# Will this change to a Trainium2 kernel pass its check?

The kernel runs 3 model parts in a row (pythia, phi, minicpm) on the 8 cores of one Trainium2 chip. It is written with Tile and Bass and kept as a source tree under src/, which a build step joins into one file. The check builds it, runs it in the instruction-level simulator with the race detector on, and compares the outputs with a reference. The source before the change passes.

## The change

~~~diff
--- a/src/common/arena.py
+++ b/src/common/arena.py
@@ -1,7 +1,7 @@
 from math import prod
 from src.common.base import BANK_BYTES, BF16, F32, PSUM
 ALIGN = 32
-RETRIES = 12
+RETRIES = 30
 SIZE = {BF16: 2, F32: 4}
 class Spec:
     def __init__(self, name, shape, dtype, born, dies, copies):
@@ -39,6 +39,9 @@
         lambda s: -s.family * (s.last - s.first + 1),
         lambda s: -s.bytes * (s.last - s.first + 1),
         lambda s: (s.first, s.last, -s.family),
+        lambda s: (-s.last, -s.family),
+        lambda s: (s.first, -s.bytes),
+        lambda s: (-s.family * (s.last - s.first + 2), s.first),
     )
     plans = []
     for order in orders:
--- a/src/common/handover.py
+++ b/src/common/handover.py
@@ -12,8 +12,8 @@
 def collect(k, i):
     landing, y = k.landing[i], k.y[i]
     k.exchange.to_root(f"out{i}", landing, lambda rank: [(landing[:, rank * NL : (rank + 1) * NL], y[:])])
-    k.stream.store(out_rows(k, i)[:, 0:NL], y[:])
-    k.stream.store(out_rows(k, i)[:, NL:], landing[:, NL:])
+    k.stream.store(out_rows(k, i)[:, 0:NL], y[:], late=True)
+    k.stream.store(out_rows(k, i)[:, NL:], landing[:, NL:], late=True)
 def deliver(k, slot, landing, pieces):
     k.exchange.to_root_at_once(slot, landing, pieces)
     for half, engine in enumerate((k.sp, k.act)):
--- a/src/common/layer.py
+++ b/src/common/layer.py
@@ -13,7 +13,7 @@
         self.exchange = Exchange(tc)
         self.pipes = [tc.alloc_semaphore(f"pipe_{what}") for what in ("filled", "emptied")]
     def close(self):
-        self.stream.flush()
+        self.stream.flush(late=True)
         self.arena.close()
 class Layer:
     def __init__(self, program, name, ins, out):
--- a/src/common/stream.py
+++ b/src/common/stream.py
@@ -5,7 +5,7 @@
         self.tiles, self.pieces, self.row = tiles if isinstance(tiles, list) else [tiles], pieces, row
 class Stream:
     def __init__(self, tc):
-        self.tc, self.nc, self.turn, self.stores = tc, tc.nc, 0, []
+        self.tc, self.nc, self.turn, self.stores, self.late = tc, tc.nc, 0, [], []
         self.sems = [tc.alloc_semaphore(f"bulk{n}") for n in range(RING)]
         self.row_sems = [tc.alloc_semaphore(f"rows{n}") for n in range(2)]
         self.ranks = {}
@@ -24,10 +24,10 @@
                 done.setdefault((self.sems[n], counts[n]), []).extend(load.tiles)
                 self.turn += 1
         self.flush()
-    def flush(self):
-        for out, in_ in self.stores:
+    def flush(self, late=False):
+        for out, in_ in [*self.stores, *(self.late if late else [])]:
             self.store_now(self.nc.sync, out, in_)
-        self.stores = []
+        self.stores, self.late = [], [] if late else self.late
     def piece(self, out, in_, engine=None):
         return (engine or self.nc.sync).dma_start(out=out, in_=in_)
     def rows(self, name, tiles, pieces):
@@ -40,8 +40,8 @@
         if id(engine) not in self.ranks:
             self.ranks[id(engine)] = engine.partition_id()
         return self.ranks[id(engine)]
-    def store(self, out, in_):
-        self.stores.append((out, in_))
+    def store(self, out, in_, late=False):
+        (self.late if late else self.stores).append((out, in_))
     def store_now(self, engine, out, in_):
         return engine.dma_start(out=out, in_=in_, cond=self.rank(engine) == 0)
 
--- a/src/minicpm/loads.py
+++ b/src/minicpm/loads.py
@@ -3,7 +3,7 @@
 from src.common.transpose import as_row, load_columns
 from src.common.weights import model_slices
 from src.minicpm.config import C, KT_F, ROW_COS, ROW_GC, ROW_SIN, WD_CUTS, WQ_CUTS
-FRONT_ROW, CACHE_ROW, GATE_ROW, DOWN_ROW = 1024, 1024, 2048, 1280
+FRONT_ROW, CACHE_ROW, GATE_ROW, DOWN_ROW = 1024, 1024, 4000, 2560
 def load_small(k):
     load_columns(k, k.gat, "g_a")
     rows = k.rows
@@ -28,6 +28,7 @@
     w_uk = Load(k.wuk, (k.wuk[:], k.ins["w_uk"].rearrange("(p k) h e -> p k (h e)", p=P)))
     w_kv = Load(k.wkv, (k.wkv[:], model_slices(k.ins["w_kv"], 0, 20)))
     k.stream.run("front", [w_q[0], w_uk, w_kv, *w_q[1:]])
+    k.stream.flush(late=True)
 def load_cache(k, after):
     loads = [_rot(k, 0), _latents(k, 0), _latents(k, 1), _rot(k, 1), _latents(k, 2), _latents(k, 3)]
     w_uv = Load(k.wuv, (k.wuv[:], k.ins["w_uv"].rearrange("(p k) h e -> p k h e", p=P)), row=CACHE_ROW)
@@ -35,7 +36,11 @@
 def load_main(k, after):
     src = k.ins["w_o"].rearrange("(j q c) n -> q j (c n)", j=4, c=5)
     w_o = Load(k.wo, (k.wo[:].rearrange("p j c n -> p j (c n)"), src))
-    k.stream.run("main", [w_o, *k.wg.loads(k.ins["w_gate"], k.ins["w_up"], row=GATE_ROW)], after)
+    gate_up = k.wg.loads(k.ins["w_gate"], k.ins["w_up"])
+    for load in gate_up[2:]:
+        load.row = GATE_ROW
+    k.stream.run("main", [w_o, *gate_up], after)
+    k.stream.flush(late=True)
 def load_down(k):
     loads = [Load(k.wdr, (k.wdr[:], k.ins["w_down"][KT_F * P :, :]))]
     tiles = k.ins["w_down"][0 : KT_F * P, :].rearrange("(p t) n -> p t n", p=P)
--- a/src/minicpm/mix.py
+++ b/src/minicpm/mix.py
@@ -55,5 +55,5 @@
             cols = k.part[:, t::10] if t < 10 else k.part[:, t : t + 10 * (B - 1) + 1 - 10 : 10]
             by_hand(k, out[h][0 : cols.shape[1], n, :], cols, k.s4[:], start=n == 0)
     copy(k, "v", k.x2s[0:31, 0:10], out[0][0:31])
-    return copy(k, "a", k.x2s[0:31, 10:20], out[1][0:31])
+    copy(k, "a", k.x2s[0:31, 10:20], out[1][0:31])
 
--- a/src/minicpm/plan.py
+++ b/src/minicpm/plan.py
@@ -59,7 +59,7 @@
     live("mix", "mix", mixrow=[P, 640], mixt=[P, 5, 4, B], x2s=[B, KD, B])
     live("mix", "ffn", part=[P, NL])
     live("mix", "ffn", F32, gz=[P, 224])
-    live("ffn", "ffn", wdr=[REM, D], wd=WD_CUTS.tiles(D), wdl=[[P, D // 2]] * 2)
+    live("mix", "ffn", wdr=[REM, D], wd=WD_CUTS.tiles(D), wdl=[[P, D // 2]] * 2)
     live("ffn", "ffn", h2t=[P, KD, B], sq2=[P, KD, B], psend=[P, N_CORES, NB], sqs=[P, B], hid=[P, 224])
     live("ffn", "ffn", hidt=[P, KT_F, B], hidr=[REM, B], fin=[P, NB])
     live("ffn", "ffn", F32, r2=[P, 1])
--- a/src/minicpm/weave.py
+++ b/src/minicpm/weave.py
@@ -108,6 +108,7 @@
     new_context(k, 1)
     normalize_context(k, 1)
 def mix(k):
+    load_down(k)
     apply_w_uv(k)
     idle(k, "before_fetch")
     send_mix(k)
@@ -117,10 +118,9 @@
     open_w_o(k)
     transpose_mix(k)
     apply_w_o(k)
-    k.x2_ready = transpose_x2(k)
+    transpose_x2(k)
     send_x2(k)
 def ffn(k):
-    load_down(k)
     residual(k)
     idle(k, "x2")
     square_x2(k)
--- a/src/pythia/down.py
+++ b/src/pythia/down.py
@@ -22,6 +22,7 @@
         if i < NT - 1:
             finish(k, following, i)
     k.exchange.settle()
+    k.stream.flush()
 def finish(k, following, i=NT - 1):
     sum_up(k, i, k.bsum[:], k.xres[:, i], engine=k.pool if i == NT - 1 else k.dve)
     if i in k.landing:
~~~

## Review

The change moves stores to a late list, moves load_down from ffn to mix, and no longer sets x2_ready. This look is to find out how Stream issues loads, semaphores and stores.

~~~text
$ cat -n src/common/stream.py | sed -n '1,60p'
1	from src.common.order import hold
2	RING = 12
3	class Load:
4	    def __init__(self, tiles, *pieces, row=None):
5	        self.tiles, self.pieces, self.row = tiles if isinstance(tiles, list) else [tiles], pieces, row
6	class Stream:
7	    def __init__(self, tc):
8	        self.tc, self.nc, self.turn, self.stores = tc, tc.nc, 0, []
9	        self.sems = [tc.alloc_semaphore(f"bulk{n}") for n in range(RING)]
10	        self.row_sems = [tc.alloc_semaphore(f"rows{n}") for n in range(2)]
11	        self.ranks = {}
12	    def run(self, name, loads, after=None):
13	        sp, done, counts = self.nc.sync, {}, [0] * RING
14	        with self.tc.tile_critical(name=name, done=done):
15	            if after is not None:
16	                hold(self.tc, self.tc.active_crit_inst, after, "stream gate")
17	            for load in loads:
18	                n = self.turn % RING
19	                if counts[n]:
20	                    sp.wait_ge(self.sems[n], counts[n])
21	                for out, in_ in load.pieces:
22	                    sp.dma_start(out=out, in_=in_, max_dma_last_dim=load.row).then_inc(self.sems[n], 16)
23	                counts[n] += 16 * len(load.pieces)
24	                done.setdefault((self.sems[n], counts[n]), []).extend(load.tiles)
25	                self.turn += 1
26	        self.flush()
27	    def flush(self):
28	        for out, in_ in self.stores:
29	            self.store_now(self.nc.sync, out, in_)
30	        self.stores = []
31	    def piece(self, out, in_, engine=None):
32	        return (engine or self.nc.sync).dma_start(out=out, in_=in_)
33	    def rows(self, name, tiles, pieces):
34	        sem = self.row_sems[0]
35	        self.row_sems.reverse()
36	        with self.tc.tile_critical(name=name, done={(sem, 16 * len(pieces)): tiles}):
37	            for out, in_ in pieces:
38	                self.nc.scalar.dma_start(out=out, in_=in_).then_inc(sem, 16)
39	    def rank(self, engine):
40	        if id(engine) not in self.ranks:
41	            self.ranks[id(engine)] = engine.partition_id()
42	        return self.ranks[id(engine)]
43	    def store(self, out, in_):
44	        self.stores.append((out, in_))
45	    def store_now(self, engine, out, in_):
46	        return engine.dma_start(out=out, in_=in_, cond=self.rank(engine) == 0)
~~~

Stream.run places all loads of a name in one tile_critical on sync, counts each of the 12 semaphores from zero per run, then flushes the stores. This look is to find out the lifetimes in the minicpm plan, including which tiles are live in the steps mix and ffn, where wdr, wd and wdl now start one step earlier.

~~~text
$ cat -n src/minicpm/plan.py | sed -n '1,80p'
1	from types import SimpleNamespace
2	from src.common.arena import Lives
3	from src.common.base import D, F32, KD, N_CORES, NL, P
4	from src.minicpm.config import (
5	    B, BL, C, FL, H, HE, HL, HQ, KT_F, KV, NB, REM, ROT, ROW, ROW_END, ST, WD_CUTS, WG_CUTS, WQ_CUTS,
6	)
7	AT = SimpleNamespace(
8	    turned_x=(0, 1), queries=6, rows=5, rms=7, w_uk=(3, 4), new=2, absorbed=(0, 1), rope=7,
9	    rot=(0, 5), early_keys=(((2, 3), (4, 5)), ((0, 1), (2, 3))), new_rows=(6, 7),
10	    received=(4, 0, 1), scores=((0, 1, 2, 3), (4, 5, 6, 7)), late_keys=((4, 5), (6, 7)), new_columns=7, new_scores=7,
11	    weights=(((0, 1), (2, 3)), ((1, 3), (4, 5), (1, 3))), context=(0, 2), inverse=(2, 6),
12	    mixed=(0, 1, 2), turned_mix=(7, 0, 1, 3, 4), w_o=(2, 6), turned_x2=(3, 4),
13	    gate_up=5, squares=7, turned_hid=(0, 1, 3, 4), shares=(2, 7, 0), out=6,
14	)
15	IDLE = dict(
16	    front=(7, 2), rope_keys=(6, 2), latents=(0, 1), queries=(2, 4), received=(2, 1), keys_2a=(6, 1), keys_2b=(4, 1),
17	    keys_3a=(6, 1), tail=(3, 1), context=(2, 1), before_fetch=(5, 10), mix=(2, 14), x2=(0, 16), activation=(2, 4),
18	    hid=(2, 1), shares=(0, 6),
19	)
20	def plan():
21	    live = Lives("minicpm")
22	    live.banks(ps=range(8))
23	    live("phi.qk", "ffn", x=[B, D])
24	    live("phi.qk", "keys", kvrecv=[B, KV])
25	    live("phi.qk", "attention", qrecv=[B, HL * ROW])
26	    live("phi.qk", "mix", mrecv=[P, 640])
27	    live("phi.qk", "ffn", x2t=[P, KD, B], precv=[P, N_CORES, NB])
28	    live("phi.out", "mix", xs=[B, NL])
29	    live("phi.qk", "query", wq=[[P, (b - a) * 480 + 32] for a, b in WQ_CUTS.cuts], gat=[P, 1, KD], rows=[1, ROW_END])
30	    live("phi.qk", "query", wkv=[P, KD, KV], wuk=[P, 2, HL * HE])
31	    live("phi.out", "keys", rot=[[P, 32, ROT]] * 2)
32	    live("phi.out", "mix", wuv=[P, 2, H, HE])
33	    live("query", "mix", wo=[P, 4, 5, NL])
34	    live("query", "ffn", wg=WG_CUTS.tiles(FL, 2))
35	    live("phi.out", "attention", lat=[[P, ST, C]] * BL)
36	    live("head", "head", sqjunk=[B, D])
37	    live("head", "query", xt=[P, KD, B])
38	    live("head", "query", F32, ssum=[B, 1], ra=[B, 1], rab=[B, HQ])
39	    live("head", "keys", F32, cm=[B, KV])
40	    live("head", "attention", qe=[P, 2, BL, 64], qr=[P, BL, 64])
41	    live("head", "attention", F32, identf=[P, P])
42	    live("query", "query", wukt=[HE, HL, 2, P], qt=[HQ, HL * B])
43	    live("query", "keys", qsend=[B, HL * ROW], kvsend=[B, KV])
44	    live("query", "query", rope=[P, ROT], sel4=[B, BL])
45	    live("query", "query", F32, rat=[HQ, B], cs=[P, 2], nsin=[P, 1], m7=[B, 2])
46	    live("query", "keys", sel=[B, BL, 64])
47	    live("query", "keys", F32, mask=[B, N_CORES], sm=[B, ROT])
48	    live("query", "attention", idp=[P, 2, H], gcb=[P, C])
49	    live("keys", "keys", F32, nrow=[B, KV], nturn=[B, ROT])
50	    live("keys", "keys", dexp=[B, N_CORES, KV], junk=[P, C])
51	    live("keys", "attention", F32, ssq=[P, 2], rst=[P, 2])
52	    live("keys", "attention", nlat=[P, 2, C + ROT], rott=[P, BL * 4, P])
53	    live("keys", "attention", copies=3, kt=[P, ST, P, 2])
54	    live("keys", "ffn", gmt=[P, 1, KD], s4=[P, B])
55	    live("attention", "attention", ncol=[P, 2, 6], pm=[P, 8, P, 2], ptw=[[P, 2, 8, H, 2]] * 2, dg=[[P, 2, H]] * 2)
56	    live("attention", "attention", F32, snew=[P, 2], mx=[[P, 4]] * 2, m4=[[P, 1]] * 2, nb=[[P, 1]] * 2)
57	    live("attention", "attention", F32, sums=[[P, 5]] * 2, total=[[P, 1]] * 2, rs=[[P, 1]] * 2, rsb=[[P, 2, H]] * 2)
58	    live("attention", "mix", ctxt=[P, 2, BL, H])
59	    live("mix", "mix", mixrow=[P, 640], mixt=[P, 5, 4, B], x2s=[B, KD, B])
60	    live("mix", "ffn", part=[P, NL])
61	    live("mix", "ffn", F32, gz=[P, 224])
62	    live("ffn", "ffn", wdr=[REM, D], wd=WD_CUTS.tiles(D), wdl=[[P, D // 2]] * 2)
63	    live("ffn", "ffn", h2t=[P, KD, B], sq2=[P, KD, B], psend=[P, N_CORES, NB], sqs=[P, B], hid=[P, 224])
64	    live("ffn", "ffn", hidt=[P, KT_F, B], hidr=[REM, B], fin=[P, NB])
65	    live("ffn", "ffn", F32, r2=[P, 1])
66	    return live
~~~

This look is to find out what the arena does with tiles whose stage ended, since late stores still refer to such tiles.

~~~text
$ cat -n src/common/arena.py | sed -n '78,135p'
78	    def serve(self, layer, name):
79	        self.layers.setdefault(name, []).append(layer)
80	    def enter(self, stage):
81	        self.now += 1
82	        assert self.stages[self.now] == stage, f"{stage} where {self.stages[self.now]} is due"
83	        for name, (specs, wrap) in self.tiles.items():
84	            plan, attribute = name.split(".")
85	            if specs[0].copies > 1:
86	                continue
87	            if specs[0].last == self.now - 1:
88	                for layer in self.layers[plan]:
89	                    delattr(layer, attribute)
90	            if specs[0].first == self.now:
91	                tile = wrap([self.place(s) for s in specs])
92	                for layer in self.layers[plan]:
93	                    setattr(layer, attribute, tile)
94	    def close(self):
95	        assert self.now == len(self.stages) - 1, f"ends in {self.stages[self.now]}"
96	    def place(self, spec):
97	        assert spec.first <= self.now <= spec.last, f"{spec.name} in {self.stages[self.now]}"
98	        at = spec.at + spec.taken % spec.copies * spec.stride
99	        spec.taken += 1
100	        return self.sbuf.tile(spec.shape, spec.dtype, name=spec.name, offset=at)
101	    def fresh(self, name):
102	        return self.place(self.tiles[name][0][0])
103	    def bank(self, name, shape, dtype):
104	        turn = self.turns[name]
105	        turn.append(turn.pop(0))
106	        return self.psum.tile(shape, dtype, name=f"{name.replace('.', '_')}_b{turn[-1]}", offset=turn[-1] * BANK_BYTES)
~~~

This look is to find out the stage list, and where the front and cache loads are issued among the phi stages.

~~~text
$ cat -n src/schedule.py | sed -n '1,80p'
1	from src.common.exchange import block
2	from src.minicpm import loads as minicpm_loads
3	from src.minicpm import queries as minicpm_queries
4	from src.minicpm import weave as minicpm_weave
5	from src.phi import down as phi_down
6	from src.phi import loads as phi_loads
7	from src.phi import weave as phi_weave
8	from src.pythia import down as pythia_down
9	from src.pythia import head as pythia_head
10	from src.pythia import loads as pythia_loads
11	from src.pythia import up as pythia_up
12	from src.pythia import weave as pythia_weave
13	STAGES = (
14	    "pythia.head", "pythia.pass_two", "pythia.attend", "pythia.up", "pythia.down", "pythia.sums",
15	    "phi.head", "phi.up", "phi.qk", "phi.v", "phi.down", "phi.out",
16	    "minicpm.head", "minicpm.query", "minicpm.keys", "minicpm.attention", "minicpm.mix", "minicpm.ffn",
17	)
18	def run(arena, pythia, phi, minicpm):
19	    def stage(name, trace, *args):
20	        arena.enter(name)
21	        return trace(*args)
22	    stage("pythia.head", pythia_head.head, pythia)
23	    stage("pythia.pass_two", pythia_weave.pass_two, pythia)
24	    stage("pythia.attend", pythia_weave.attend, pythia)
25	    stage("pythia.up", pythia_up.up, pythia)
26	    stage("pythia.down", pythia_loads.load_residual, pythia)
27	    phi_loads.load_up(phi)
28	    pythia_down.down(pythia)
29	    with block(pythia, pythia_down.traffic(pythia, phi), alternate=True):
30	        stage("pythia.sums", pythia_down.sums, pythia, phi)
31	        stage("phi.head", phi_weave.head, phi)
32	        pythia_down.finish(pythia, phi)
33	    stage("phi.up", phi_weave.up, phi)
34	    arena.enter("phi.qk")
35	    with block(phi, phi_down.traffic(phi, minicpm), minicpm_queries.traffic(minicpm)):
36	        phi_weave.qk(phi)
37	        minicpm_loads.load_small(minicpm)
38	        minicpm_loads.load_front(minicpm)
39	        stage("phi.v", phi_weave.v, phi)
40	        stage("phi.down", phi_weave.down, phi)
41	        arrived = stage("phi.out", phi_weave.out, phi, minicpm)
42	        minicpm_loads.load_cache(minicpm, arrived)
43	        phi.exchange.settle()
44	        stage("minicpm.head", minicpm_weave.head, minicpm)
45	        stage("minicpm.query", minicpm_weave.query, minicpm)
46	        phi_down.send_rest(phi)
47	        stage("minicpm.keys", minicpm_weave.keys, minicpm)
48	        phi.exchange.settle()
49	        phi_down.finish_rest(phi)
50	        stage("minicpm.attention", minicpm_weave.attention, minicpm)
51	        stage("minicpm.mix", minicpm_weave.mix, minicpm)
52	        stage("minicpm.ffn", minicpm_weave.ffn, minicpm)
~~~

The late stores read k.y and k.landing from collect. This look is to find out where pythia collects.

~~~text
$ cat -n src/pythia/down.py | sed -n '1,60p'
1	from src.common.base import CHUNKS, P
2	from src.common.exchange import Traffic
3	from src.common.handover import collect, hand_over, landings, store_x
4	from src.common.heads import output_products
5	from src.common.partials import chunk_pipeline, scatter, sum_up
6	from src.pythia.config import NT
7	def products(k, ps, i, c):
8	    return output_products(k, ps, i, c, NT, lambda f: k.hid[f][:, i * P : (i + 1) * P])
9	def down(k):
10	    cells = [(i, c) for i in range(NT) for c in range(CHUNKS)]
11	    chunk_pipeline(
12	        k, "down", 4, [(k.part[i], c) for i, c in cells], lambda n, ps: products(k, ps, *cells[n]),
13	        emptied=[*k.wdown, *k.wo, k.mixT, k.mixR, *k.hid],
14	    )
15	def traffic(k, following):
16	    handed = len(following.x)
17	    slots = [f"sum{i}" for i in range(NT)] + [f"x{i}" if i < handed else f"out{i}" for i in range(NT)]
18	    return Traffic(slots, [*k.recv, *following.x, *landings(k, range(handed, NT))])
19	def sums(k, following):
20	    for i in range(NT):
21	        scatter(k, f"sum{i}", k.recv[i], k.part[i])
22	        if i < NT - 1:
23	            finish(k, following, i)
24	    k.exchange.settle()
25	def finish(k, following, i=NT - 1):
26	    sum_up(k, i, k.bsum[:], k.xres[:, i], engine=k.pool if i == NT - 1 else k.dve)
27	    if i in k.landing:
28	        collect(k, i)
29	    else:
30	        hand_over(k, f"x{i}", following.x[i], k.y[i][:])
31	        store_x(k, i, following.x[i])
~~~

This look is to find out where tiles with fixed lifetimes are declared, above all y in pythia, and the stage it ends in.

~~~text
$ grep -rnE 'live\(|banks\(' src
src/pythia/weave.py:9:    qkv_banks(k, 2)
src/pythia/weave.py:39:    qkv_banks(k, 3)
src/pythia/head.py:65:    qkv_banks(k, 0)
src/pythia/head.py:79:    qkv_banks(k, 1)
src/pythia/plan.py:7:    live.banks(warm=[3], gains=[6], trig=[2], qkv=[0, 1, 2, 3, 4, 5, 0, 1])
src/pythia/plan.py:8:    live.banks(turned=[4, 5, 6, 7, 4, 5, 6, 7, 4, 5, 6, 7, 6, 7, 6])
src/pythia/plan.py:9:    live.banks(turned_heads=[0, 1, 5, 6], scores=[2], probs=[3], values=[7], mix=[6], bup=[6])
src/pythia/plan.py:10:    live.banks(up=[4, 5, 0, 1], chunk=[0, 1, 2, 3])
src/pythia/plan.py:11:    live("head", "head", x=[[P, D]] * NT, rows=[4, D], angles=[2 * NT, P * ROT])
src/pythia/plan.py:12:    live("head", "pass_two", bout=[P, 2, NL])
src/pythia/plan.py:13:    live("head", "head", copies=2, junk=[P, 1024])
src/pythia/plan.py:14:    live("head", "head", F32, trig=[P, ROT, 2, NT])
src/pythia/plan.py:15:    live("head", "head", F32, copies=4, bnst=[P, 30], acc=[P, 2], mv=[P, 2], rstd=[P, 1])
src/pythia/plan.py:16:    live("head", "pass_two", haT=[P, KD, T], wqkv=WQKV_CUTS.tiles(NQ, 3), bup16=[JT, P])
src/pythia/plan.py:17:    live("head", "pass_two", copies=2, xn=[P, D])
src/pythia/plan.py:18:    live("head", "pass_two", F32, gains=[P, KD, 4])
src/pythia/plan.py:19:    live("head", "attend", qkT=[P, 2 * HL, T], v=[P, NT, HL, E + 1], mix=[P, 2, 3 * P], bqkv=[P, 3, NQ])
src/pythia/plan.py:20:    live("head", "attend", F32, cos2=[P, NT, 2 * ROT], sin2=[P, NT, 2 * ROT])
src/pythia/plan.py:21:    live("head", "up", hmT=[P, KD, T], wup=WUP_CUTS.tiles(FL))
src/pythia/plan.py:22:    live("head", "phi.head", F32, bsum=[P, NL])
src/pythia/plan.py:23:    live("pass_two", "attend", copies=2, qk=[P, 2 * HL, E], prob=[P, T], pt=[P, NT, P])
src/pythia/plan.py:24:    live("pass_two", "attend", F32, copies=2, rot=[P, 2 * HL, 2 * ROT], rot_a=[P, 2 * HL, 2 * ROT])
src/pythia/plan.py:25:    live("pass_two", "attend", F32, copies=2, rot_b=[P, 2 * HL, 2 * ROT], shifted=[P, T])
src/pythia/plan.py:26:    live("pass_two", "attend", F32, copies=4, nmax=[P, 1], rinv=[P, HL, 1])
src/pythia/plan.py:27:    live("pass_two", "up", F32, bup=[P, JT])
src/pythia/plan.py:28:    live("pass_two", "down", mixT=[P, 2, T], mixR=[P, T])
src/pythia/plan.py:29:    live("attend", "down", hid=[[P, T]] * JT, wo=[[P, D]] * 3, wdown=[[P, D]] * JT)
src/pythia/plan.py:30:    live("down", "phi.head", part=[[P, N_CORES, NL]] * NT, recv=[[P, N_CORES, NL]] * NT, xres=[P, NT, NL])
src/pythia/plan.py:31:    live("down", "phi.up", y=[[P, NL]] * NT)
src/pythia/plan.py:32:    live("down", "phi.head", F32, four=[P, 4, NL], two=[P, 2, NL], one=[P, NL])
src/pythia/qkv.py:11:def qkv_banks(k, i):
src/common/partials.py:6:def chunk_banks(k, count):
src/common/partials.py:11:    tiles, steps = chunk_banks(k, depth), []
src/common/arena.py:19:    def banks(self, **turns):
src/phi/weave.py:72:    k.acc0, k.part = chunk_banks(k, CHUNKS), [k.part_first, k.part_last]
src/phi/plan.py:7:    live.banks(warm=[0], turned=[6, 7], spread=[7], up=[0, 1, 2, 3, 4, 5])
src/phi/plan.py:8:    live.banks(qk=[6, 0], v=[3, 4], turned_heads=[2, 5], scores=[6, 5, 0, 1], probs=[6, 0], values=[1, 6], mix=[0, 1])
src/phi/plan.py:9:    live.banks(chunk=[7, 2, 5, 3, 4, 0, 1, 6, 7, 2])
src/phi/plan.py:10:    live("pythia.down", "head", columns=[P, 2, KD])
src/phi/plan.py:11:    live("pythia.down", "up", x=[[P, D]] * NT, wup=WUP_CUTS.tiles(FL), bout=[P, 2, NL])
(117 lines in all)
~~~

In src/pythia/plan.py line 31, y lives from down to phi.up, and pythia collects the last row tile in finish. This look is to find out which loads phi's stages up and qk make, and in what order.

~~~text
$ cat -n src/phi/weave.py | sed -n '1,80p'
1	from src.common.base import CHUNKS, P
2	from src.common.heads import JT, NQ, mix_transpose, sum_biases
3	from src.common.matmul import warm
4	from src.common.partials import chunk_banks
5	from src.common.transpose import copy
6	from src.phi.attention import mix_values, scores, share_mix, transpose_p, transpose_qk
7	from src.phi.config import NT
8	from src.phi.down import down_first, down_last, down_rest, finish_first, residual
9	from src.phi.loads import keep_residual, load_down, load_qkv, load_wo
10	from src.phi.norm import finish_stats, gains, normalize, scale_x, spread_stats, stats, turn_x
11	from src.phi.qkv import angles, finish_qk, finish_v, project_qk, project_v
12	from src.phi.up import finish_up, open_up, project_up, save_up
13	def head(k):
14	    k.qk_acc, k.v_acc, k.s = ([None] * NT for _ in range(3))
15	    keep_residual(k)
16	    turn_x(k, 0)
17	    gains(k)
18	    scale_x(k, 0)
19	    stats(k, 0)
20	    warm(k, k.bank("warm", [P, 512])[:], 2)
21	def up(k):
22	    load_qkv(k)
23	    load_down(k)
24	    open_up(k)
25	    project_up(k, 0, 3)
26	    for g, (t0, t1) in enumerate(((3, 6), (6, 8), (8, 10), (10, 12)), 1):
27	        turn_x(k, g)
28	        scale_x(k, g)
29	        stats(k, g)
30	        if g == 4:
31	            sum_biases(k)
32	            finish_stats(k)
33	        project_up(k, t0, t1)
34	    spread_stats(k)
35	    copy(k, "g", k.bupf[:], k.bup[:])
36	    project_up(k, 12, 14)
37	    normalize(k, 0)
38	    normalize(k, 1)
39	    project_up(k, 14, 16)
40	    normalize(k, 2)
41	    project_up(k, 16, 18)
42	    normalize(k, 3)
43	    normalize(k, 4)
44	    project_up(k, 18, 20, by_feature=True)
45	    save_up(k)
46	def qk(k):
47	    load_wo(k)
48	    k.pool.memset(k.mix[:, :, NQ:], 0.0)
49	    project_qk(k, 0, 0, 1, 2, 3)
50	    project_qk(k, 1, 0)
51	    project_qk(k, 0, 4)
52	    finish_up(k, 0, 5)
53	    angles(k)
54	    finish_qk(k, 0)
55	    finish_up(k, 5, 7)
56	    project_qk(k, 1, 1, 2)
57	    transpose_qk(k, 0)
58	    project_qk(k, 1, 3)
59	    scores(k, 0)
60	    project_qk(k, 1, 4)
61	def v(k):
62	    finish_qk(k, 1)
63	    project_v(k, 0, 0, 18)
64	    transpose_qk(k, 1)
65	    project_v(k, 0, 18, 20)
66	    project_v(k, 1, 0, 4)
67	    scores(k, 1)
68	    finish_v(k, 0)
69	    project_v(k, 1, 4, 20)
70	    finish_v(k, 1)
71	def down(k):
72	    k.acc0, k.part = chunk_banks(k, CHUNKS), [k.part_first, k.part_last]
73	    transpose_p(k, 0)
74	    down_first(k, 0, 1, range(3))
75	    transpose_p(k, 1)
76	    down_first(k, 1, 2, range(3))
77	    mix_values(k, 0)
78	    down_first(k, 2, 3, range(3))
79	    mix_values(k, 1)
80	    mix_transpose(k, 0)
~~~

phi.up runs load_qkv, whose run is likely the old flush of pythia's collected y; now load_front in phi.qk sends it after y's last stage. This look is to find out which tiles of phi are born in qk, where the late store of pythia's y would be issued, and the stage phi's own y ends in.

~~~text
$ cat -n src/phi/plan.py | sed -n '1,50p'
1	from src.common.arena import Lives
2	from src.common.base import D, F32, KD, N_CORES, NL, P
3	from src.common.heads import E, FL, HL, JT, NQ
4	from src.phi.config import GROUP, ROT, T, NT, WQKV_CUTS, WUP_CUTS
5	def plan():
6	    live = Lives("phi")
7	    live.banks(warm=[0], turned=[6, 7], spread=[7], up=[0, 1, 2, 3, 4, 5])
8	    live.banks(qk=[6, 0], v=[3, 4], turned_heads=[2, 5], scores=[6, 5, 0, 1], probs=[6, 0], values=[1, 6], mix=[0, 1])
9	    live.banks(chunk=[7, 2, 5, 3, 4, 0, 1, 6, 7, 2])
10	    live("pythia.down", "head", columns=[P, 2, KD])
11	    live("pythia.down", "up", x=[[P, D]] * NT, wup=WUP_CUTS.tiles(FL), bout=[P, 2, NL])
12	    live("pythia.down", "v", bqkv=[P, 3, NL])
13	    live("head", "down", xres=[P, NT, NL])
14	    live("head", "up", xg=[P, KD, NT, P + 2])
15	    live("head", "up", F32, gbf=[P, KD, 2], stats=[P, NT, 30])
16	    live("up", "up", F32, mv=[P, NT, 2], s32=[P, 2, NT], scaled=[P, GROUP, T])
17	    live("up", "up", F32, copies=2, shifts=[P, GROUP, T])
18	    live("up", "up", s16=[[P, 2, NT]] * 2, bup=[P, JT])
19	    live("up", "qk", wqk=WQKV_CUTS.tiles(NQ, 2))
20	    live("up", "v", hT=[P, KD, T], wv=WQKV_CUTS.tiles(NQ), cos=[P, NT, ROT], sin=[P, NT, ROT])
21	    live("up", "out", wdown=[[P, D]] * JT)
22	    live("up", "down", F32, spread=[P, 2, T], saved=[P, JT, NT, P + 2], up_bias=[P, JT], bupf=[P, JT], bsum=[P, NL])
23	    live("qk", "v", F32, cos2=[P, NT, 2 * ROT], sin2=[P, NT, 2 * ROT], neg=[P, NT, HL])
24	    live("qk", "v", F32, full=[P, 2, NQ], rot_a=[P, 2, HL, 2 * ROT], rot_b=[P, 2, HL, 2 * ROT])
25	    live("qk", "v", qk=[P, NT, 2 * HL, E], qkT=[E, 2 * HL, T])
26	    live("qk", "down", p=[[P, HL, (tt + 1) * P] for tt in range(NT)])
27	    live("qk", "down", F32, sums=[P, NT, HL])
28	    live("qk", "down", mix=[P, NT, 3 * P])
29	    live("qk", "out", hid=[P, JT, T], mixR=[P, T])
30	    live("qk", "out", recv_first=[P, N_CORES, NL])
31	    live("qk", "minicpm.keys", recv_last=[P, N_CORES, NL])
32	    live("v", "down", v=[P, NT, NQ])
33	    live("qk", "out", wo=[[P, D]] * 3)
34	    live("down", "down", pT=[[P, HL, tt + 1, P] for tt in range(NT)])
35	    live("down", "down", F32, rinv=[P, NT, HL])
36	    live("down", "out", mixT=[P, 2, T])
37	    live("down", "out", part_first=[P, N_CORES, NL])
38	    live("down", "minicpm.keys", part_last=[P, N_CORES, NL])
39	    live("down", "minicpm.keys", F32, rest=[P, NT, NL])
40	    live("out", "out", four=[P, 4, NL])
41	    live("out", "minicpm.ffn", y=[[P, NL]] * NT)
42	    live("out", "out", F32, two=[P, 2, NL], one=[P, NL])
43	    return live
~~~

This look is to find out what the numbers of row tiles are in pythia and phi, since collect runs in pythia only for row tiles past those handed over.

~~~text
$ grep -rnE '^(NT|T|D|NL|N_CORES|KD|P|B|NT, T|T, NT|.*\bNT\b.*=|.*\bREM\b.*=|WD_CUTS|WG_CUTS|WQ_CUTS)' src
src/pythia/config.py:4:T = 512
src/pythia/config.py:5:NT = T // P
src/pythia/head.py:12:PAIR = (0, 1)
src/pythia/plan.py:11:    live("head", "head", x=[[P, D]] * NT, rows=[4, D], angles=[2 * NT, P * ROT])
src/pythia/plan.py:19:    live("head", "attend", qkT=[P, 2 * HL, T], v=[P, NT, HL, E + 1], mix=[P, 2, 3 * P], bqkv=[P, 3, NQ])
src/pythia/plan.py:20:    live("head", "attend", F32, cos2=[P, NT, 2 * ROT], sin2=[P, NT, 2 * ROT])
src/pythia/plan.py:30:    live("down", "phi.head", part=[[P, N_CORES, NL]] * NT, recv=[[P, N_CORES, NL]] * NT, xres=[P, NT, NL])
src/common/base.py:2:BF16 = mybir.dt.bfloat16
src/common/base.py:8:PSUM = bass.MemoryType.PSUM
src/common/base.py:9:P = 128
src/common/base.py:10:D = 2560
src/common/base.py:11:KD = D // P
src/common/base.py:12:N_CORES = 8
src/common/base.py:13:NL = D // N_CORES
src/common/base.py:16:BANK_BYTES = 2048
src/common/heads.py:13:BIASES = ("b_q", "b_k", "b_v", "b_o", "b_down")
src/phi/down.py:22:            lambda c=c: output_products(k, k.acc0[c][:], 0, c, NT, _hid(k, 0), range(j0, JT), first=False),
src/phi/config.py:4:T = 256
src/phi/config.py:5:NT = T // P
src/phi/plan.py:11:    live("pythia.down", "up", x=[[P, D]] * NT, wup=WUP_CUTS.tiles(FL), bout=[P, 2, NL])
src/phi/plan.py:16:    live("up", "up", F32, mv=[P, NT, 2], s32=[P, 2, NT], scaled=[P, GROUP, T])
src/phi/plan.py:18:    live("up", "up", s16=[[P, 2, NT]] * 2, bup=[P, JT])
src/phi/plan.py:20:    live("up", "v", hT=[P, KD, T], wv=WQKV_CUTS.tiles(NQ), cos=[P, NT, ROT], sin=[P, NT, ROT])
src/phi/plan.py:22:    live("up", "down", F32, spread=[P, 2, T], saved=[P, JT, NT, P + 2], up_bias=[P, JT], bupf=[P, JT], bsum=[P, NL])
src/phi/plan.py:23:    live("qk", "v", F32, cos2=[P, NT, 2 * ROT], sin2=[P, NT, 2 * ROT], neg=[P, NT, HL])
src/phi/plan.py:25:    live("qk", "v", qk=[P, NT, 2 * HL, E], qkT=[E, 2 * HL, T])
src/phi/attention.py:7:PAIRS = [slice(h, h + 2) for h in range(0, HL, 2)]
src/build.py:3:The modules import each other as usual, by full path: "from src.common.arena import place", "from src.common import arena".
src/build.py:4:The walk starts at src/main.py. In the joined file each module's top-level names get the module's path as a prefix, so two
src/minicpm/config.py:3:B = 32
src/minicpm/config.py:4:BL = 4
src/minicpm/config.py:16:REM = 32
src/minicpm/config.py:20:WQ_CUTS = Cuts(((0, 14), (14, 20)))
src/minicpm/config.py:21:WG_CUTS = Cuts(((0, 5), (5, 10), (10, 15), (15, 20)))
src/minicpm/config.py:22:WD_CUTS = Cuts(((0, 2), (2, 4), (4, 5)))
src/minicpm/plan.py:62:    live("ffn", "ffn", wdr=[REM, D], wd=WD_CUTS.tiles(D), wdl=[[P, D // 2]] * 2)
src/minicpm/plan.py:64:    live("ffn", "ffn", hidt=[P, KT_F, B], hidr=[REM, B], fin=[P, NB])
~~~

pythia's NT is 4 (T 512 over P 128) and two row tiles are handed to phi, so y[2] and y[3] are collected. Arena.enter places the phi.qk tiles before the late store of y is issued. This look is to find, in the docs' Tile pages, what happens when a tile placed at an offset covers an older tile that is used again afterwards.

~~~text
$ grep -rnE offset= docs
(library or docs, not printed)
~~~

The grep pointed to docs/trainium-docs/programming-models/02-tile.md line 48: tiles with offsets may overlap, and the new tile's first write waits for the older tile's last use. Whether the scheduler may move y's store ahead of those writes decides. This look is to find which schedule mode src asks for.

~~~text
$ grep -rnE 'manual_schedule|TileContext\(|in_order|program_order|priority|schedul' src
src/main.py:10:from src.schedule import STAGES, run
src/main.py:17:        ctx.enter_context(tc.manual_schedule())
src/report.py:7:from src.schedule import STAGES
~~~

This look is to find what the Tile page says of the order kept on one engine, of manual scheduling, and of its deadlock message.

~~~text
$ grep -rnE 'manual_schedule|Deadlock|program order|trace order|reorder' docs/trainium-docs/programming-models/02-tile.md
(library or docs, not printed)
~~~

src/main.py line 17 enters manual_schedule without engines, so by 02-tile.md line 184 each engine issues in the written order inside that region; by line 206 the compile stops with a deadlock where the only instruction that would free a wanted pool slot is written later on the engine of the one that wants it. The placement of y[2] and y[3] was not computed. The question is whether a sync load of phi.qk lies on them.

## Verdict

1. The change moves collect's stores to a late list, flushed after load_front, after load_main and at close; it also starts the w_down tiles in mix and adds packing orders.
2. Pythia NT is 4 and two row tiles are handed to phi, so y[2] and y[3] are collected in finish, before phi.up. pythia/plan.py line 31 ends y at phi.up. Before, load_qkv, first in phi.up (phi/weave.py line 22), likely flushed them in time.
3. Now load_front sends them in phi.qk, after Arena.enter has placed the qk tiles, and after the sync loads of front. 02-tile.md line 48 makes a first write on y's bytes wait for y's last use; main.py line 17 and 02-tile.md lines 184 and 206 fix sync's order. A wq, wkv or wuk load on those bytes waits for a store behind it on sync: a cycle.
4. Open: the offsets were not computed, so that overlap is likely, not shown.
5. phi's y lives to minicpm.ffn (phi/plan.py line 41), so load_main's flush is in time.
6. Open, weighed lower: the height with w_down live in mix, the semaphore counts of Stream.run, and what stands behind load_down on sync. The heaviest risk is the cycle of step 3.

Forecast: deadlock.

## The check

~~~text
tile_stack_pythia_phi_minicpm_b.py: 49 modules, 2318 lines
E   concourse.bass_interp.DeadlockException: Deadlock detected!
E   Tile minicpm_rows_0_6953 (needed by I-11590, InstRemoteWaitInc from src/common/stream.py:36) is waiting for a slot of tag 'offset=177248 bytes=640 bufs=1 align_bytes=32' of pool 'sbuf' (bufs=1); live tiles on the bytes of that tag's free slots: pythia_y_3_1721.
E   If tiles on the same bytes must be live at the same time, give one of them other bytes, for example with offset= or a larger ring window.
Core 0 deadlocked waiting for tile slot minicpm_rows_0_6953 (space=SB, bytes=81920, tag=Some("offset=177248 bytes=640 bufs=1 align_bytes=32_sbuf_95")) in I-11590
(cores stuck: [0]; every core's waits and its program are in check.log)
1 failed
~~~

## Finding the cause

The sync load cycle was not what stopped the build: minicpm_rows waits for the bytes of pythia_y_3, offset 177248, from src/common/stream.py line 36. This look is to find what check.log prints of the store that frees pythia_y_3 and of what stands ahead of it.

~~~text
$ grep -rnE 'y_3|minicpm_rows|SP\b|stream.py|waiting|release' check.log
3:Core 0, ins I-11591, InstNoOp from src/common/stream.py:36 deadlocked waiting for instruction I-11590, InstRemoteWaitInc from src/common/stream.py:36 to start in instruction I-11591
4:Core 0, ins I-7110, BassTileCriticalSection from src/common/stream.py:36 deadlocked waiting for instruction I-11590, InstRemoteWaitInc from src/common/stream.py:36 to start in instruction I-7110
5:Core 0, ins I-7110, BassTileCriticalSection from src/common/stream.py:36 deadlocked waiting for instruction I-11591, InstNoOp from src/common/stream.py:36 to start in instruction I-7110
6:Core 0, ins I-7114, InstRemoteWaitInc from src/common/stream.py:36 deadlocked waiting for instruction I-11590, InstRemoteWaitInc from src/common/stream.py:36 to complete in instruction I-7114
7:Core 0, ins I-7114, InstRemoteWaitInc from src/common/stream.py:36 deadlocked waiting for instruction I-7110, BassTileCriticalSection from src/common/stream.py:36 to start in instruction I-7114
8:Core 0, ins I-11592, InstNoOp from src/common/stream.py:36 deadlocked waiting for instruction I-7114, InstRemoteWaitInc from src/common/stream.py:36 to start in instruction I-11592
9:Core 0, ins I-11592, InstNoOp from src/common/stream.py:36 deadlocked waiting for instruction I-7110, BassTileCriticalSection from src/common/stream.py:36 to start in instruction I-11592
10:Core 0, ins I-11593, InstRemoteWaitInc from src/common/stream.py:36 deadlocked waiting for instruction I-7114, InstRemoteWaitInc from src/common/stream.py:36 to complete in instruction I-11593
11:Core 0, ins I-11593, InstRemoteWaitInc from src/common/stream.py:36 deadlocked waiting for instruction I-11592, InstNoOp from src/common/stream.py:36 to start in instruction I-11593
12:Core 0, ins I-11599, InstNoOp from src/common/stream.py:14 deadlocked waiting for instruction I-11592, InstNoOp from src/common/stream.py:36 to start in instruction I-11599
13:Core 0, ins I-7116, BassTileCriticalSection from src/common/stream.py:14 deadlocked waiting for instruction I-11599, InstNoOp from src/common/stream.py:14 to start in instruction I-7116
14:Core 0, ins I-7121, InstRemoteWaitInc from src/common/stream.py:14 deadlocked waiting for instruction I-7116, BassTileCriticalSection from src/common/stream.py:14 to start in instruction I-7121
15:Core 0, ins I-7122, InstRemoteWaitInc from src/common/stream.py:14 deadlocked waiting for instruction I-7116, BassTileCriticalSection from src/common/stream.py:14 to start in instruction I-7122
16:Core 0, ins I-7122, InstRemoteWaitInc from src/common/stream.py:14 deadlocked waiting for instruction I-7121, InstRemoteWaitInc from src/common/stream.py:14 to start in instruction I-7122
17:Core 0, ins I-7123, InstRemoteWaitInc from src/common/stream.py:14 deadlocked waiting for instruction I-7116, BassTileCriticalSection from src/common/stream.py:14 to start in instruction I-7123
[cut]
~~~

This look is to find how phi's loads of the up stage are written, where the stores could be sent while y is still within its stages.

~~~text
$ cat -n src/phi/loads.py | sed -n '1,30p'
1	from concourse import bass
2	from src.common.base import NL, P
3	from src.common.heads import JT, bias_load, wo_loads
4	from src.common.stream import Load
5	from src.common.transpose import load_columns
6	from src.phi.config import NT
7	def load_up(k):
8	    k.stream.run("phi_up", [*k.wup.loads(k.ins["w_up"]), bias_load(k)])
9	    load_columns(k, k.columns, "g_a", "b_a")
10	def load_qkv(k):
11	    angles = lambda name: k.ins[name][:, :].rearrange("(t p) c -> p t c", t=NT)
12	    loads = k.wqk.loads(k.ins["w_q"], k.ins["w_k"])
13	    loads.insert(2, Load(
14	        [k.cos, k.sin, k.bup], (k.cos[:], angles("cos")), (k.sin[:], angles("sin")),
15	        (k.bup[:], k.ins["b_up"][:].rearrange("(m j) -> m j", j=JT)),
16	    ))
17	    k.stream.run("phi_qkv", loads + k.wv.loads(k.ins["w_v"]))
18	def load_down(k):
19	    src = k.ins["w_down"][:, :].rearrange("(m j) n -> m j n", m=P)
20	    k.stream.run("phi_down", [Load(t, (t[:], src[:, j, :])) for j, t in enumerate(k.wdown)])
21	def load_wo(k):
22	    k.stream.run("phi_wo", wo_loads(k))
23	def keep_residual(k):
24	    mine = bass.ds(k.stream.rank(k.pool) * NL, NL)
25	    for tt in range(NT):
26	        k.stream.piece(k.xres[:, tt, :], k.x[tt][:, mine], k.pool)
~~~

The printed lines of check.log chain the front section (stream.py:14) and the rows sections (stream.py:36) back to I-11590, the instruction that needs minicpm_rows. src/phi/loads.py lines 18 to 20 load phi_down within phi.up, where pythia's y still lives. The question is whether stores flushed there let the build and the run through.

minicpm_rows (offset 177248, 640 bytes) waits for the bytes of pythia_y_3. The arena ends y at phi.up (pythia/plan.py line 31) and may give the bytes to rows, born in phi.qk. The written order is manual: load_small writes rows (stream.py line 36) before load_front runs. In check.log the front section's I-11599 waits for I-11592 of a rows section, whose start leads back to I-11590, and the stores wait behind the front section. So the rows write waits for the last read of y[3], and that store waits behind the rows write. The change set this off with late=True in collect together with flush(late=True) in load_front; before, the store went out with the next run, in phi.up.

~~~diff
--- a/src/minicpm/loads.py
+++ b/src/minicpm/loads.py
@@ -28,7 +28,6 @@
     w_uk = Load(k.wuk, (k.wuk[:], k.ins["w_uk"].rearrange("(p k) h e -> p k (h e)", p=P)))
     w_kv = Load(k.wkv, (k.wkv[:], model_slices(k.ins["w_kv"], 0, 20)))
     k.stream.run("front", [w_q[0], w_uk, w_kv, *w_q[1:]])
-    k.stream.flush(late=True)
 def load_cache(k, after):
     loads = [_rot(k, 0), _latents(k, 0), _latents(k, 1), _rot(k, 1), _latents(k, 2), _latents(k, 3)]
     w_uv = Load(k.wuv, (k.wuv[:], k.ins["w_uv"].rearrange("(p k) h e -> p k h e", p=P)), row=CACHE_ROW)
--- a/src/phi/loads.py
+++ b/src/phi/loads.py
@@ -18,6 +18,7 @@
 def load_down(k):
     src = k.ins["w_down"][:, :].rearrange("(m j) n -> m j n", m=P)
     k.stream.run("phi_down", [Load(t, (t[:], src[:, j, :])) for j, t in enumerate(k.wdown)])
+    k.stream.flush(late=True)
 def load_wo(k):
     k.stream.run("phi_wo", wo_loads(k))
 def keep_residual(k):
~~~

The stores of y[2] and y[3] now follow phi_down's loads inside phi.up, before any tile of phi.qk is placed, so minicpm_rows should find its bytes released. The build likely completes and the check likely passes; the earlier w_down load in mix is the remaining doubt.

~~~text
tile_stack_pythia_phi_minicpm_b.py: 49 modules, 2318 lines
Relative error of output 0 in the simulator: 3.905e-03
Relative error of output 1 in the simulator: 5.797e-03
Relative error of output 2 in the simulator: 7.379e-03
1 passed
~~~

The fix was run again with one part left out at a time (lines of the changed kernel):
- src/minicpm/loads.py:31: not needed, the check passes without it.
- src/phi/loads.py:21: needed, the last part left.

What is left of the fix, which passes:

~~~diff
--- a/src/phi/loads.py
+++ b/src/phi/loads.py
@@ -18,6 +18,7 @@
 def load_down(k):
     src = k.ins["w_down"][:, :].rearrange("(m j) n -> m j n", m=P)
     k.stream.run("phi_down", [Load(t, (t[:], src[:, j, :])) for j, t in enumerate(k.wdown)])
+    k.stream.flush(late=True)
 def load_wo(k):
     k.stream.run("phi_wo", wo_loads(k))
 def keep_residual(k):
~~~

## Why

The change made collect's stores late, so the store of pythia's y[3], planned through phi.up (src/pythia/plan.py line 31), was written behind load_front's loads on sync in phi.qk. The build's message shows minicpm_rows, born in phi.qk, waiting for bytes on which pythia_y_3 is live. In check.log the front section (stream.py line 14) waits, through sections of line 36, for I-11590, which needs minicpm_rows. With flush(late=True) behind phi_down, in phi.up, the check passed, also with load_front's flush kept. Step 3 of the verdict had the right store but named loads of wq, wkv or wuk on sync; the tile was rows, loaded on the scalar queue.

In these runs the build failed with y[3]'s store written behind a load onto its bytes, and held with it written within y's planned stages, as before the change.

Read before the verdict: src/common/stream.py:1-60, src/minicpm/plan.py:1-80, src/common/arena.py:78-135, src/schedule.py:1-80, src/pythia/down.py:1-60, src/phi/weave.py:1-80, src/phi/plan.py:1-50.
